# Will this change to a Trainium2 kernel pass its check?

The kernel runs 3 model parts in a row (persimmon, moonl, qwen317) on the 8 cores of one Trainium2 chip. It is written with Tile and Bass and kept as a source tree under src/, which a build step joins into one file. The check builds it, runs it in the instruction-level simulator with the race detector on, and compares the outputs with a reference. The source before the change passes.

## The change

~~~diff
--- a/src/common/places.py
+++ b/src/common/places.py
@@ -6,7 +6,7 @@
     "ident": _const(0, 256), "mask": _const(256, 256), "ones": _const(512, 256), "pick": _const(768, 32),
     "first_rows": _const(8096, 4096),
     "vec": _const(800, 480), "eps": (32 / 1024, 1280 / 1024, 1312 / 1024), "own16": _const(1344, 32), "own": _const(1376, 192),
-    "source": _const(9248, 96), "vec_rows": _const(1632, 256), "vec_raw": _const(1888, 32), "vec_down": _const(1920, 64), "same32": _const(9344, 256), "pick_i": _const(2848, 1152),
+    "source": _const(9248, 96), "vec_rows": _const(1632, 256), "vec_raw": _const(1888, 32), "vec_down": _const(1920, 64), "pick_i": _const(2848, 1152),
     "stats": (160 / 1024, *((2144 + 160 * i) / 1024 for i in range(4))),
     "rows": _const(4000, 4096),
     "x_own": _const(8096, 4096),
@@ -49,7 +49,7 @@
     "k_past": (4, A + 10, W + 106.5, W + 84, W + 110.5), "v_past": (16, W),
     "q_kT": (8, W + 16, A + 24), "q_w_qkv": (16, W + 60), "q_w_o": (8, W + 76),
     "q_x_own": (0.75, A + 9.25), "q_mine": (1 / 32, A + 9), "q_xT_own": (0.375, W + 119), "q_xT": _const(4000, 3072), "q_yT": (0.375, W + 119.5),
-    "q_sqT": (3, W + 121), "q_h": (1, W + 31), "q_hi": (1, W + 32), "q_lo": (1, W + 33), "q_part": (1, W + 35), "q_arrived": (8, W + 36), "q_y2": (1, W + 44), "q_one": (0.125, W + 45),
+    "q_sqT": (3, W + 121), "q_h": (4, W + 31), "q_part": (1, W + 35), "q_arrived": (8, W + 36), "q_y2": (1, W + 44), "q_one": (0.125, W + 45),
     "q_qk": (1, W + 45.125), "q_u": (1, W + 46.125), "q_t": (1, W + 28), "q_sq2": (1, W + 29), "q_qkv": (0.75, W + 30),
     "q_qm": (1, A + 10), "q_p": (1, A + 11), "q_pT": (1, A + 12), "q_dot": (0.5, A + 13), "q_fresh": (0.0625, A + 13.5),
     "q_mix": (0.1875, A + 13.625),
--- a/src/qwen317/heads.py
+++ b/src/qwen317/heads.py
@@ -3,18 +3,9 @@
 from src.common.types import ACT, ALU, BF, F32
 from src.qwen317 import config as c
 def project(ctx, plan):
-    plan.four = Banks(ctx, "q_qkv", [5]).next([c.ROWS, 4 * c.HEAD], F32)
+    ps = Banks(ctx, "q_qkv", [5]).next([c.ROWS, 4, c.HEAD], F32)
     for k in range(c.KT):
-        g = k % c.GROUPS
-        ctx.nc.tensor.matmul(plan.four[32 * g : 32 * g + 32, :], plan.h[:, k, :], plan.w_qkv[:, k, :], start=k < c.GROUPS,
-                             stop=k >= c.KT - c.GROUPS)
-def add_groups(ctx, plan):
-    nc, hi, lo = ctx.nc, *(ctx.tile(name, [c.ROWS, 4 * c.HEAD], BF) for name in ("q_hi", "q_lo"))
-    nc.scalar.copy(hi[:], plan.four[:])
-    nc.vector.tensor_tensor(lo[:], plan.four[:], hi[:], ALU.subtract)
-    ps = Banks(ctx, "q_qkv", [7]).next([c.ROWS, 4, c.HEAD], F32)
-    for n, half in enumerate((hi, lo)):
-        nc.tensor.matmul(ps[:].rearrange("p a c -> p (a c)"), plan.same[:], half[:], start=n == 0, stop=n == 1)
+        ctx.nc.tensor.matmul(ps[:], plan.h[:, k, :], plan.w_qkv[:, k, :], start=k == 0, stop=k == c.KT - 1)
     return ps
 def norm_and_turn(ctx, plan, ps):
     nc, one = ctx.nc, plan.one
--- a/src/qwen317/loads.py
+++ b/src/qwen317/loads.py
@@ -15,9 +15,11 @@
     ctx.stream.rows(plan.w_o, ctx.ins["qwen317_w_o"], order="(k p) c -> p k c")
 def cache(ctx, name):
     return ctx.ins[f"qwen317_{name}_past"].rearrange("b h (p s) e -> p b (h s) e", s=c.ST)
-def values(ctx, plan):
-    plan.v_past = ctx.tile("v_past", [P, c.BATCH, c.ST, c.HEAD], BF)
-    ctx.stream.load(plan.v_past, *((plan.v_past[:, b : b + 8], cache(ctx, "v")[:, b : b + 8]) for b in (0, 8)))
+def values(ctx, plan, half):
+    if half == 0:
+        plan.v_past = ctx.tile("v_past", [P, c.BATCH, c.ST, c.HEAD], BF)
+    some = slice(8 * half, 8 * half + 8)
+    ctx.stream.load(plan.v_past, (plan.v_past[:, some], cache(ctx, "v")[:, some]))
 def keys(ctx, quarter):
     k_past = ctx.tile("k_past", [P, 4, c.ST, c.HEAD], BF)
     ctx.stream.load(k_past, (k_past[:], cache(ctx, "k")[:, 4 * quarter : 4 * quarter + 4]))
@@ -48,10 +50,6 @@
     by_four = plan.own_row[:].rearrange("p (d e f) -> p d e f", d=2, f=4)
     for n in range(c.GROUPS):
         where(by_four[:, :, :, n], [[-16, 2], [-4, 4]], -33 * n, 1, ALU.not_equal, 1.0)
-    plan.same = ctx.tile("same32", [P, P], BF)
-    g.memset(plan.same[:], 0.0)
-    for n in range(1 - c.GROUPS, c.GROUPS):
-        where(plan.same[:], [[-1, P]], 32 * n, 1, ALU.not_equal, 1.0)
     g.memset(plan.head[:], 0.0)
     for n in range(c.ROWS // 16):
         block = ctx.tile("head_block", [P, 1], F32)
--- a/src/qwen317/take.py
+++ b/src/qwen317/take.py
@@ -27,12 +27,12 @@
     for r in range(CORES):
         nc.tensor.matmul(ps[:], ctx.const.ident[:], plan.xT[:, r, :], start=r == 0, stop=r == CORES - 1)
     y = ctx.tile("q_yT", [P, n], BF)
-    plan.h, plan.squares = ctx.tile("q_h", [P, c.KT, c.PAIR], BF), ctx.tile("q_sqT", [P, BLOCKS, c.ROWS], BF)
+    plan.h, plan.squares = ctx.tile("q_h", [P, c.KT, c.ROWS], BF), ctx.tile("q_sqT", [P, BLOCKS, c.ROWS], BF)
     by_block, times = (lambda tile: tile[:].rearrange("p (k b) -> p k b", b=c.BATCH)), c.ROWS // c.BATCH
     for k in range(c.KT):
         if k == 4:
             nc.vector.tensor_copy(y[:], ps[:])
-        values = by_block(ps if k < 4 else y)[:, k % BLOCKS, :].unsqueeze(1).broadcast_to([P, c.HEADS_A_KEY, c.BATCH])
+        values = by_block(ps if k < 4 else y)[:, k % BLOCKS, :].unsqueeze(1).broadcast_to([P, times, c.BATCH])
         nc.vector.tensor_scalar_mul(plan.h[:, k, :].rearrange("p (r b) -> p r b", b=c.BATCH), values, ctx.const.col("qwen317_g_a", k))
     nc.scalar.activation(plan.squares[:].rearrange("p k (r b) -> p k r b", b=c.BATCH),
                          by_block(y).unsqueeze(2).broadcast_to([P, BLOCKS, times, c.BATCH]), ACT.Square)
--- a/src/schedule.py
+++ b/src/schedule.py
@@ -90,8 +90,7 @@
     output.store(plan.hg_arrived)
     ctx.stage()
     q_loads.weights(ctx, after, "kv")
-    q_loads.values(ctx, after)
-    q_loads.output(ctx, after)
+    q_loads.values(ctx, after, 0)
     m_up.run(ctx, plan)
     ctx.stage()
 def moonl_ends_and_qwen(ctx, before, plan):
@@ -99,13 +98,16 @@
     m_down.begin(ctx, before)
     with ctx.tc.manual_schedule(engines=ENGINES):
         take.part(ctx, plan, before.hid_last, before.w_down)
+        ctx.stream.hold(plan.arrived)
+        q_loads.values(ctx, plan, 1)
+        q_loads.output(ctx, plan)
         out.prepare(ctx, plan)
         m_down.tile(ctx, before, 0)
         m_down.tile(ctx, before, 1)
         take.total(ctx, plan)
-        q_heads.project(ctx, plan)
+        ps = q_heads.project(ctx, plan)
         take.norm(ctx, plan)
-        q_heads.norm_and_turn(ctx, plan, q_heads.add_groups(ctx, plan))
+        q_heads.norm_and_turn(ctx, plan, ps)
         m_down.send(ctx, before, "m_down", (0, 1), ctx.trigger)
         m_down.tile(ctx, before, 4)
         m_down.send(ctx, before, "m_down_2", (4,))
@@ -118,8 +120,9 @@
         q_attention.softmax(ctx, plan, s)
         m_down.tile(ctx, before, 3, ("act",))
         m_down.send(ctx, before, "m_down_3", (2, 3))
-        m_down.collect(ctx, before, (4,))()
+        add = m_down.collect(ctx, before, (4,))
         q_attention.mix(ctx, plan)
+        add()
         out.begin(ctx, plan, before.y)
         out.send(ctx, plan, before.y)
         m_down.collect(ctx, before, (2, 3))()
~~~

## Review

The change drops the tiles same32, q_hi and q_lo, widens q_h to 4 KiB, and splits the v_past load across stages with a hold. Which tiles lie at which offsets in the placement table?

~~~text
$ cat -n src/common/places.py | sed -n '1,80p'
1	SBUF_KB = 207.5
2	W, A = 16.5, 145.0
3	def _const(byte, size):
4	    return (size / 1024, byte / 1024)
5	CONST = {
6	    "ident": _const(0, 256), "mask": _const(256, 256), "ones": _const(512, 256), "pick": _const(768, 32),
7	    "first_rows": _const(8096, 4096),
8	    "vec": _const(800, 480), "eps": (32 / 1024, 1280 / 1024, 1312 / 1024), "own16": _const(1344, 32), "own": _const(1376, 192),
9	    "source": _const(9248, 96), "vec_rows": _const(1632, 256), "vec_raw": _const(1888, 32), "vec_down": _const(1920, 64), "same32": _const(9344, 256), "pick_i": _const(2848, 1152),
10	    "stats": (160 / 1024, *((2144 + 160 * i) / 1024 for i in range(4))),
11	    "rows": _const(4000, 4096),
12	    "x_own": _const(8096, 4096),
13	    "q_raw": _const(8096, 1024), "own_row": _const(9120, 64), "head": _const(9184, 32), "head_block": _const(9216, 32),
14	    "table": _const(12192, 3072), "swing": _const(15264, 1536),
15	    "m_turn_k": _const(12192, 512), "m_turn_q": _const(12704, 512), "m_cs": _const(13216, 256),
16	    "q_table": _const(13472, 2048), "of_batch": _const(15520, 1024),
17	}
18	PERSIMMON = {
19	    "w_qk_in": (4, *(W + 24 + 4 * n for n in range(4))), "w_v_in": (4, W + 40, W + 44), "w_qkv": (24, W),
20	    "w_o": (16, *(W + 24 + 16 * a for a in range(4))),
21	    "w_up": (16, *(W + 88.5 + 16 * m for m in range(2))),
22	    "w_down": (8, W, W + 8, W + 16, W + 120.5),
23	    "h": (24, A), "b_qkv": (1.5, A + 59.5), "bias": (1.5, W + 124.5), "moments": (1 / 32, 1568 / 1024, 1600 / 1024, 2784 / 1024, 2816 / 1024), "b_col": (1, A + 57),
24	    "x_half": (2, W + 88.5, W + 90.5), "x": (4, *(W + 92.5 + 4 * i for i in range(5))), "n1": (4, *(W + 112.5 + 4 * i for i in range(3))),
25	    "qT": (6, A + 24), "kT": (3, A + 30), "v": (3, A + 33), "sq": (2, A + 36), "qn": (2, A + 38, A + 40), "turned": (1, A + 42, A + 43),
26	    "tmp": (2, A + 44), "p": (1.5, A + 47, A + 48.5, A + 50), "pT": (1.5, A + 51.5, A + 53, A + 54.5),
27	    "one": (1 / 32, *(A + 56 + i / 32 for i in range(15))), "mix_out": (3, A + 56.5), "mix_in": (3, A + 59.5),
28	    "cs": (0.375, A + 46), "gain_swap": (0.125, A + 46.375), "gains": (0.25, A + 46.5), "gain_row": (0.25, A + 46.75),
29	    "shift": (1 / 32, A + 56.5 - 1 / 32), "minus_mean": (1 / 32, A + 46.75), "unit": (0.1875, A + 46.5), "shift_row": (0.75, W + 126.5),
30	    "sq2": (3, A + 51), "x1_hi": (3, A + 56.5), "x1_lo": (3, A + 32), "mean2": (0.375, A + 45), "root2": (0.375, A + 45.375),
31	    "x1": (8, A + 24), "h2": (3, A + 36), "h2_all": (9, A, A + 3, A + 9, A + 15),
32	    "hid": (12, A + 39), "relu": (1.5, A + 51, A + 52.5, A + 54), "y0": (4, A + 51),
33	    "part": (6, A + 56, A + 32), "arrived": (6, *(A + 6 * a for a in range(4))),
34	}
35	MOONL = {
36	    "m_w_q": (54, W + 24), "m_w_kv": (10.5, W + 78),
37	    "m_w_lift": (18, W + 88.5), "m_w_kT": (9, W + 106.5),
38	    "m_w_o": (12, W, W + 12, A + 39),
39	    "m_w_gu": (24, W + 24), "m_w_down": (12, W + 48),
40	    "m_n1": (3, W + 115.5), "m_h": (2, W + 118.5), "m_lat_own": (1, W + 120.5), "m_lat": (5, A), "m_latT": (5, A + 5),
41	    "m_qT": (2, A + 10), "m_rot": (1.5, A + 12), "m_t1": (3, A + 13.5), "m_t2": (3, W + 121.5), "m_rotT": (1, W + 124.5),
42	    "m_qL": (5.75, A + 32), "m_p": (1.25, A + 56, A + 57.25, A + 58.5), "m_pT": (2, A + 18, A + 20), "m_mixL": (5.75, A + 24),
43	    "m_mixT": (2, A + 30), "m_one": (1 / 32, *(A + 55 + i / 32 for i in range(16))), "m_sq": (1, A + 38),
44	    "m_x3": (6, A + 32), "m_h3": (2, A), "m_sqT": (2, A + 2), "m_x3_hi": (2, A + 4), "m_x3_lo": (2, A + 6), "m_root": (0.5, A + 8), "m_h3_all": (7.5, W + 88.5, W + 91, W + 96),
45	    "m_hid": (5, A + 44), "m_hid_last": (0.125, A + 8.5), "m_th": (1.25, A + 10, A + 11.25), "m_gate": (1.25, A + 12.5, A + 13.75),
46	    "m_part": (3, W + 103.5, W + 88.5, A + 55, A + 58, W + 91.5), "m_arrived": (3, A, A + 3, A + 6, A + 16, A + 19), "m_y1": (3, W + 116),
47	}
48	QWEN = {
49	    "k_past": (4, A + 10, W + 106.5, W + 84, W + 110.5), "v_past": (16, W),
50	    "q_kT": (8, W + 16, A + 24), "q_w_qkv": (16, W + 60), "q_w_o": (8, W + 76),
51	    "q_x_own": (0.75, A + 9.25), "q_mine": (1 / 32, A + 9), "q_xT_own": (0.375, W + 119), "q_xT": _const(4000, 3072), "q_yT": (0.375, W + 119.5),
52	    "q_sqT": (3, W + 121), "q_h": (1, W + 31), "q_hi": (1, W + 32), "q_lo": (1, W + 33), "q_part": (1, W + 35), "q_arrived": (8, W + 36), "q_y2": (1, W + 44), "q_one": (0.125, W + 45),
53	    "q_qk": (1, W + 45.125), "q_u": (1, W + 46.125), "q_t": (1, W + 28), "q_sq2": (1, W + 29), "q_qkv": (0.75, W + 30),
54	    "q_qm": (1, A + 10), "q_p": (1, A + 11), "q_pT": (1, A + 12), "q_dot": (0.5, A + 13), "q_fresh": (0.0625, A + 13.5),
55	    "q_mix": (0.1875, A + 13.625),
56	}
57	PLACES = CONST | PERSIMMON | MOONL | QWEN
~~~

The table puts q_h at W+31, where 4 KiB ends at W+35, the start of q_part; m_w_gu (24 at W+24) covers the same range, and v_past (16 at W) meets m_w_o (12 at W and W+12). In which order does the schedule load and hold the tiles ahead of the changed lines?

~~~text
$ cat -n src/schedule.py | sed -n '1,80p'
1	from concourse import mybir
2	from src.common import exchange, warm
3	from src.common.arena import Banks
4	from src.common.types import ENGINES
5	from src.moonl import attention as m_attention
6	from src.moonl import down as m_down
7	from src.moonl import latent
8	from src.moonl import loads as m_loads
9	from src.moonl import oproj as m_oproj
10	from src.moonl import query
11	from src.moonl import up as m_up
12	from src.moonl.plan import Plan as Moonl
13	from src.persimmon import attention, down, heads, ln1, ln2, loads, oproj, up
14	from src.persimmon import config as p
15	from src.persimmon.plan import Plan as Persimmon
16	from src.qwen317 import attention as q_attention
17	from src.qwen317 import heads as q_heads
18	from src.qwen317 import loads as q_loads
19	from src.qwen317 import out, take
20	from src.qwen317.plan import Plan as Qwen
21	def persimmon(ctx, plan, after):
22	    loads.x(ctx, plan, (0,), 2)
23	    loads.x(ctx, plan, (1,))
24	    loads.vectors(ctx, plan)
25	    loads.qkv(ctx, plan)
26	    loads.x(ctx, plan, (2, 3, 4, 5))
27	    heads.load_rows(ctx, plan)
28	    ctx.const.first(ctx)
29	    loads.biases(ctx, plan)
30	    loads.own_rows(ctx, plan)
31	    ctx.const.load_later(ctx)
32	    loads.o(ctx, plan)
33	    attention.run(ctx, plan, oproj.begin(ctx, plan))
34	    loads.up(ctx, plan)
35	    loads.down(ctx, plan)
36	    ctx.stage()
37	    ctx.const.later(ctx)
38	    oproj.receive(ctx, plan)
39	    ln2.run(ctx, plan)
40	    ctx.stream.hold(plan.hg_arrived)
41	    m_loads.q(ctx, after)
42	    up.run(ctx, plan)
43	    m_loads.lift(ctx, after)
44	    ctx.stage()
45	    m_loads.tables(ctx, after)
46	    q_loads.masks(ctx, later := Qwen())
47	    q_loads.tables(ctx, later)
48	    finish = down.run(ctx, plan, lambda a: moonl_begins(ctx, plan, after, a), lambda a: load_ahead(ctx, plan, after, a))
49	    ctx.stage()
50	    return finish, later
51	def load_ahead(ctx, before, plan, a):
52	    if a:
53	        ctx.stream.hold(before.sent[a])
54	        m_loads.o(ctx, plan, a - 1)
55	    if a == 1:
56	        m_loads.turn_lift(ctx, plan)
57	def moonl_begins(ctx, before, plan, a):
58	    plan.y0 = before.y
59	    if a < latent.CHUNKS:
60	        latent.squares(ctx, plan, a)
61	    if a == latent.CHUNKS - 1:
62	        latent.norm(ctx, plan)
63	def moonl(ctx, plan, after, finish_before):
64	    latent.turn_own(ctx, plan)
65	    latent.project(ctx, plan)
66	    with ctx.tc.manual_schedule(engines={mybir.EngineType.PE}):
67	        query.run(ctx, plan, lambda: latent.turn_all(ctx, plan))
68	        finish_before()
69	    output = exchange.Publish(ctx, "0", 0, plan.y0, [(0, p.TILES)])
70	    output.send()
71	    ctx.stream.hold(plan.lat_arrived)
72	    keys = [q_loads.keys(ctx, quarter) for quarter in range(4)]
73	    m_loads.gate_up(ctx, plan)
74	    m_loads.down(ctx, plan)
75	    q_loads.weights(ctx, after, "q")
76	    m_attention.run(ctx, plan)
77	    m_attention.lift(ctx, plan)
78	    ctx.stage()
79	    m_oproj.run(ctx, plan)
80	    ctx.stage()
~~~

Where does the mixed stage with the new hold begin?

~~~text
$ cat -n src/schedule.py | sed -n '80,150p'
80	    ctx.stage()
81	    ring = Banks(ctx, "kT", [2, 3])
82	    for quarter in range(4):
83	        q_loads.turn_keys(ctx, after, quarter, keys[quarter], ring)
84	        if quarter == 0:
85	            m_oproj.residual(ctx, plan)
86	    ctx.stage()
87	    take.prepare(ctx, after, plan.x3_hi, plan.x3_lo)
88	    ctx.stage()
89	    ctx.stream.hold(plan.hg_arrived)
90	    output.store(plan.hg_arrived)
91	    ctx.stage()
92	    q_loads.weights(ctx, after, "kv")
93	    q_loads.values(ctx, after)
94	    q_loads.output(ctx, after)
95	    m_up.run(ctx, plan)
96	    ctx.stage()
97	def moonl_ends_and_qwen(ctx, before, plan):
98	    ctx.const.log_and_exp(ctx)
99	    m_down.begin(ctx, before)
100	    with ctx.tc.manual_schedule(engines=ENGINES):
101	        take.part(ctx, plan, before.hid_last, before.w_down)
102	        out.prepare(ctx, plan)
103	        m_down.tile(ctx, before, 0)
104	        m_down.tile(ctx, before, 1)
105	        take.total(ctx, plan)
106	        q_heads.project(ctx, plan)
107	        take.norm(ctx, plan)
108	        q_heads.norm_and_turn(ctx, plan, q_heads.add_groups(ctx, plan))
109	        m_down.send(ctx, before, "m_down", (0, 1), ctx.trigger)
110	        m_down.tile(ctx, before, 4)
111	        m_down.send(ctx, before, "m_down_2", (4,))
112	        q_attention.queries(ctx, plan)
113	        m_down.collect(ctx, before, (0, 1))()
114	        exchange.publish(ctx, "1_a", 1, before.y, [(0, 2)])
115	        ctx.stage()
116	        m_down.tile(ctx, before, 2, ("act",))
117	        s = q_attention.scores(ctx, plan)
118	        q_attention.softmax(ctx, plan, s)
119	        m_down.tile(ctx, before, 3, ("act",))
120	        m_down.send(ctx, before, "m_down_3", (2, 3))
121	        m_down.collect(ctx, before, (4,))()
122	        q_attention.mix(ctx, plan)
123	        out.begin(ctx, plan, before.y)
124	        out.send(ctx, plan, before.y)
125	        m_down.collect(ctx, before, (2, 3))()
126	        exchange.publish(ctx, "1_b", 1, before.y, [(2, 4)], direct=True)
127	        warm.pe(ctx, 4, before.w_down[:, 0, :512], 2)
128	        out.store(ctx, plan)
129	def run(ctx):
130	    first, second = Persimmon(), Moonl()
131	    finish, third = persimmon(ctx, first, second)
132	    moonl(ctx, second, third, finish)
133	    moonl_ends_and_qwen(ctx, second, third)
~~~

The projection now targets a three-dimensional view in bank 5 and keeps it until norm_and_turn, ahead of which no add_groups stands. How do Arena and Banks place tiles?

~~~text
$ cat -n src/common/arena.py | sed -n '1,60p'
1	from contextlib import ExitStack
2	from src.common.places import PLACES, SBUF_KB
3	KB = 1024
4	BANK = 2 * KB
5	SIZE = {"bfloat16": 2, "float32": 4}
6	class Arena:
7	    def __init__(self, tc):
8	        self.stack, self.count, self.turns = ExitStack(), 0, {}
9	        self.sb = self.stack.enter_context(tc.sbuf_pool(name="arena", bufs=1))
10	        self.ps = self.stack.enter_context(tc.psum_pool(name="banks", bufs=1))
11	    def _tag(self, name):
12	        self.count += 1
13	        return f"{name}_{self.count}"
14	    def tile(self, name, shape, dtype):
15	        size, *slots = PLACES[name]
16	        turn = self.turns[name] = self.turns.get(name, -1) + 1
17	        offset, need = int(slots[turn % len(slots)] * KB), SIZE[dtype.name]
18	        for n in shape[1:]:
19	            need *= n
20	        assert need <= size * KB and offset + need <= SBUF_KB * KB and offset % 32 == 0, (name, need, size, offset)
21	        return self.sb.tile(shape, dtype, name=name, tag=self._tag(name), offset=offset)
22	    def bank(self, name, shape, dtype, bank):
23	        return self.ps.tile(shape, dtype, name=name, tag=self._tag(name), offset=bank * BANK)
24	    def close(self):
25	        self.stack.close()
26	class Banks:
27	    def __init__(self, ctx, name, banks):
28	        self.mem, self.name, self.banks, self.turn = ctx.mem, name, list(banks), 0
29	    def next(self, shape, dtype):
30	        bank = self.banks[self.turn % len(self.banks)]
31	        self.turn += 1
32	        return self.mem.bank(self.name, shape, dtype, bank)
~~~

Which PSUM banks and which SBUF tiles do the MoonL down tiles claim?

~~~text
$ cat -n src/moonl/down.py | sed -n '1,70p'
1	from src.common import order, sums
2	from src.common.arena import Banks
3	from src.common.exchange import Exchange
4	from src.common.pipeline import Pipeline
5	from src.common.types import ALU, BF, F32, OWN, P
6	from src.moonl import config as c
7	def begin(ctx, plan):
8	    plan.arrived = {i: ctx.tile("m_arrived", [P, c.WIDTH], BF) for i in range(c.TILES)}
9	    plan.y, plan.parts = ctx.tile("m_y1", [c.MY_TOKENS, c.WIDTH], BF), {}
10	    plan.pipe, plan.ring, plan.sums = Pipeline(ctx, "m_down"), Banks(ctx, "m_down", (0, 2, 3)), Banks(ctx, "m_sum", [6, 7, 1])
11	def tile(ctx, plan, i, engines=("act", "dve")):
12	    nc, part = ctx.nc, ctx.tile("m_part", [P, c.WIDTH], BF)
13	    banks = [plan.ring.next([P, 512], F32) for _ in range(c.WIDTH // 512)]
14	    with plan.pipe.section() as s:
15	        for a, y in enumerate(banks):
16	            cols = slice(512 * a, 512 * a + 512)
17	            for k in range(c.HT):
18	                last = nc.tensor.matmul(y[:], plan.hid[:, k, i].rearrange("p r j -> p (r j)"), plan.w_down[:, k, cols],
19	                                        start=k == 0, stop=k == c.HT - 1)
20	            engine = engines[(a + i) % len(engines)]
21	            s.wait(engine, "full", s.add("full", last))
22	            s.add(engine, nc.scalar.mul(part[:, cols], y[:], 0.5) if engine == "act" else nc.vector.tensor_scalar_mul(part[:, cols], y[:], 0.5))
23	        s.finish([plan.hid, plan.w_down], "full")
24	        s.finish([part, *banks], "act", "dve")
25	    plan.parts[i] = part
26	def send(ctx, plan, stream, tiles, behind=None):
27	    with Exchange(ctx, [plan.arrived[i][:] for i in tiles], stream) as ex:
28	        for i in tiles:
29	            ex.scatter(plan.arrived[i][:], plan.parts[i][:], "R (S j) f -> S (R j) f", j=OWN)
30	            if behind is not None:
31	                order.behind(ctx, ex.trigger, behind, "the decode layer's rows go first")
32	def collect(ctx, plan, tiles):
33	    n, lo, hi = c.MY_TOKENS, 32 * (OWN * min(tiles) // 32), OWN * (max(tiles) + 1)
34	    ys = [plan.sums.next([n, 512], F32) for _ in range(c.WIDTH // 512)]
35	    for a, y in enumerate(ys):
36	        sums.groups(ctx, y, lambda i: plan.arrived[i][:, 512 * a : 512 * a + 512], tiles, False)
37	    def add():
38	        for a, y in enumerate(ys):
39	            cols = slice(512 * a, 512 * a + 512)
40	            ctx.nc.vector.tensor_tensor(plan.y[lo:hi, cols], y[lo:hi, :], plan.x3[lo:hi, cols], ALU.add)
41	    return add
~~~

What do the Qwen attention functions claim and read, above all v_past and the of_batch mask with its PAIR columns?

~~~text
$ cat -n src/qwen317/attention.py | sed -n '1,80p'
1	from src.common import evac
2	from src.common.arena import Banks
3	from src.common.types import ACT, ALU, AX, BF, F32, P
4	from src.qwen317 import config as c
5	def queries(ctx, plan):
6	    nc, one = ctx.nc, plan.one
7	    ps = Banks(ctx, "q_qT", [5]).next([P, c.ROWS], BF)
8	    nc.tensor.transpose(ps[:], plan.qkv[:, 0, :], ctx.const.ident[:])
9	    plan.qm, dot = ctx.tile("q_qm", [P, c.BATCH, c.PAIR], BF), ctx.tile("q_dot", [c.ROWS, c.HEAD], F32)
10	    nc.vector.tensor_tensor(plan.qm[:], ps[:, : c.PAIR].unsqueeze(1).broadcast_to([P, c.BATCH, c.PAIR]), plan.of_batch[:], ALU.mult)
11	    nc.vector.tensor_tensor(dot[:], plan.qkv[:, 0, :], plan.qkv[:, 1, :], ALU.mult)
12	    nc.vector.reduce_sum(one[:, 12:13], dot[:], axis=AX.X)
13	def scores(ctx, plan):
14	    s = Banks(ctx, "q_s", [4]).next([c.ROWS, c.PAST], F32)
15	    for b in range(c.BATCH):
16	        g = b % c.GROUPS
17	        ctx.nc.tensor.matmul(s[32 * g : 32 * g + 32, :], plan.qm[:, b, :], plan.kT[b // 8][:, b % 8, :], start=b < c.GROUPS,
18	                             stop=b >= c.BATCH - c.GROUPS)
19	    return s
20	def softmax(ctx, plan, s):
21	    nc, one = ctx.nc, plan.one
22	    plan.p, plan.fresh = ctx.tile("q_p", [c.ROWS, c.PAST], BF), ctx.tile("q_fresh", [c.ROWS, c.PAIR], BF)
23	    nc.vector.reduce_max(one[:, 13:14], s[:], axis=AX.X)
24	    nc.vector.tensor_scalar(one[:, 14:15], one[:, 13:14], one[:, 12:13], -1.0, ALU.max, ALU.mult)
25	    nc.scalar.activation(plan.p[:], s[:], ACT.Exp, bias=one[:, 14:15], scale=1.0, accum_out=one[:, 15:16])
26	    nc.scalar.activation(one[:, 16:17], one[:, 12:13], ACT.Exp, bias=one[:, 14:15], scale=1.0)
27	    nc.vector.tensor_tensor(one[:, 17:18], one[:, 15:16], one[:, 16:17], ALU.add)
28	    nc.vector.reciprocal(one[:, 18:19], one[:, 17:18])
29	    nc.vector.tensor_scalar_mul(plan.p[:], plan.p[:], one[:, 18:19])
30	    nc.vector.tensor_scalar(plan.fresh[:], plan.own_row[:], one[:, 16:17], one[:, 18:19], ALU.mult, ALU.mult)
31	def mix(ctx, plan):
32	    nc = ctx.nc
33	    ring, pT = Banks(ctx, "q_pT", [4, 1]), ctx.tile("q_pT", [P, c.ST, c.ROWS], BF)
34	    for k, on in ((0, "act"), (2, "dve")):
35	        ps = ring.next([P, 2, c.ROWS], BF)
36	        for a in range(2):
37	            nc.tensor.transpose(ps[:, a, :], plan.p[:, 128 * (k + a) : 128 * (k + a) + 128], ctx.const.ident[:])
38	        evac.copy(ctx, pT[:, k : k + 2, :], ps[:], on=on)
39	    out = Banks(ctx, "q_mix", [5]).next([P, 2, c.BATCH], F32)
40	    nc.tensor.matmul(out[:].rearrange("p d b -> p (d b)"), plan.qkv[:, 2, :], plan.fresh[:], start=True, stop=False)
41	    by_head = pT[:].rearrange("p k (g d b) -> p k g d b", g=c.GROUPS, d=2)
42	    for ks in ((0, 1), (2, 3)):
43	        for b in range(c.BATCH):
44	            for k in ks:
45	                nc.tensor.matmul(out[:, :, b], plan.v_past[:, b, k, :], by_head[:, k, b % c.GROUPS, :, b], start=False,
46	                                 stop=b == c.BATCH - 1 and k == c.ST - 1)
47	    plan.mix = ctx.tile("q_mix", [P, 5 * c.BATCH], BF)
48	    nc.gpsimd.memset(plan.mix[:], 0.0)
49	    evac.copy(ctx, plan.mix[:, 16:80].rearrange("p (d z b) -> p d z b", d=2, b=c.BATCH)[:, :, 0, :], out[:], on="act")
~~~

What are ROWS, PAIR, KT, GROUPS and BATCH, which fix the size of q_h?

~~~text
$ cat -n src/qwen317/config.py | sed -n '1,30p'
1	BATCH, WIDTH, HEAD, PAST, HEADS_A_KEY = 16, 2048, 128, 512, 2
2	BEFORE = 1536
3	EPS = 1e-6
4	SCALE = 0.088388348
5	KT = WIDTH // 128
6	ST = PAST // 128
7	GROUPS = 4
8	PAIR = HEADS_A_KEY * BATCH
9	ROWS = GROUPS * PAIR
10	SOURCE = 7
11	EIGHT = ("core_a", "core_b", "hbm")
12	SHARDS = {
13	    "qwen317_w_q": (None, EIGHT), "qwen317_w_k": (None, EIGHT), "qwen317_w_v": (None, EIGHT),
14	    "qwen317_k_past": (None, EIGHT, None, None), "qwen317_v_past": (None, EIGHT, None, None), "qwen317_w_o": (EIGHT, None),
15	}
~~~

ROWS is 4 * 32 = 128 and KT 16, so q_h needs 16 * 128 * 2 = 4096 bytes and fits. Deferred add reads bank 1 (ring 6, 7, 1) after mix claims bank 1 for q_pT. What do the docs say about an explicit offset, a release and manual_schedule?

~~~text
$ grep -rnE 'offset=|release|manual_schedule|deadlock' docs
(library or docs, not printed)
~~~

On which engines does evac.copy issue for the on argument, which fixes where add stands behind the copies of q_pT?

~~~text
$ cat -n src/common/evac.py | sed -n '1,30p'
1	from src.common.types import ACT, ALU
2	def copy(ctx, out, in_, scale=None, on=None):
3	    nc = ctx.nc
4	    act = ctx.turn() if on is None else on == "act"
5	    if act:
6	        if scale is None:
7	            nc.scalar.copy(out, in_)
8	        else:
9	            nc.scalar.mul(out, in_, scale)
10	    elif scale is None:
11	        nc.vector.tensor_copy(out, in_)
12	    else:
13	        nc.vector.tensor_scalar_mul(out, in_, scale)
14	def affine(ctx, out, in_, scale, bias, on=None):
15	    act = ctx.turn() if on is None else on == "act"
16	    if act:
17	        ctx.nc.scalar.activation(out, in_, ACT.Identity, bias=bias, scale=scale)
18	    else:
19	        ctx.nc.vector.tensor_scalar(out, in_, scale, bias, ALU.mult, ALU.add)
~~~

What are the widths and tile counts in MoonL, and which engines does ENGINES name?

~~~text
$ grep -rnE 'WIDTH.*=|^TILES|^ENGINES|^HT\b|^GROUP' src
src/qwen317/config.py:1:BATCH, WIDTH, HEAD, PAST, HEADS_A_KEY = 16, 2048, 128, 512, 2
src/qwen317/config.py:7:GROUPS = 4
src/moonl/config.py:2:TOKENS, WIDTH, HEADS, NOPE, ROT, LAT, HIDDEN = 640, 1536, 12, 128, 64, 384, 4096
src/moonl/config.py:6:TILES = TOKENS // 128
src/moonl/config.py:13:HT = MY_HIDDEN // 128
src/common/types.py:7:ENGINES = {mybir.EngineType.PE, mybir.EngineType.Activation, mybir.EngineType.DVE}
src/common/types.py:9:GROUP = [list(range(CORES))]
src/persimmon/config.py:2:TOKENS, WIDTH, HEADS, HEAD, HIDDEN = 768, 2048, 32, 64, 8192
src/persimmon/config.py:6:TILES = TOKENS // 128
src/persimmon/config.py:13:HT = MY_HIDDEN // 128
src/persimmon/up.py:5:GROUPS = ((0, 1, 2), (3,), (4,), (5,), (6,), (7,))
~~~

MoonL WIDTH is 1536, so one collect claims 1536 / 512 = 3 banks. The docs search pointed to docs/trainium-docs/programming-models/02-tile.md, lines 48 to 66 and 184 on. What must a first write on the bytes of an earlier tile wait for, when that tile has a reader written later?

~~~text
$ cat -n docs/trainium-docs/programming-models/02-tile.md | sed -n '44,68p'
(library or docs, not printed)
~~~

What does the region do when the order as written conflicts with a wait?

~~~text
$ cat -n docs/trainium-docs/programming-models/02-tile.md | sed -n '182,261p'
(library or docs, not printed)
~~~

02-tile.md line 206 covers a slot that is freed later on the same engine, and lines 48 and 58 the wait for a last use. The bank 1 cycle is closed by the lines read. The shape rule for the new projection stays open.

## Verdict

1. The change widens the projection, splits the v_past load behind a new hold, and defers the adds of collect((4,)) until after mix.
2. q_h: 16 * 128 * 2 = 4096 bytes, W+31 to W+35, where q_part begins; it fits. The projection stays in bank 5; the down ring uses 0, 2, 3, and q_qT claims 5 after norm_and_turn.
3. Bank 1: moonl/down.py line 10 gives the sums ring 6, 7, 1; WIDTH 1536 / 512 = 3 banks per collect, so the third y of collect((4,)) lies in bank 1. Its last reader is the DVE addition in add (line 40).
4. qwen317/attention.py line 33 gives q_pT banks 4 and 1; the second pair of PE transposes writes bank 1 and DVE copies it out (lines 34 to 38).
5. Before, add() stood ahead of mix and freed bank 1. Now it stands behind mix. manual_schedule fixes PE, Activation and DVE to written order (types.py line 7 lists three in the region by schedule.py line 100).
6. The transposes wait for add's last use of bank 1, add waits behind the DVE copy, and the copy waits for the transposes. By 02-tile.md, line 48 gives the wait for the last use and line 184 the written order per listed engine; together they likely end in a deadlock at build.
7. Open: the three-dimensional output against a two-dimensional operand in project, and the bytes and order of the held v_past and q_w_o loads. Both weigh less than step 6.

Forecast: deadlock.

## The check

~~~text
tile_stack_persimmon_moonl_qwen317.py: 46 modules, 1832 lines
E   concourse.bass_interp.DeadlockException: Deadlock detected!
E   Tile q_pT_5033 (needed by I-5034, InstMatmult from src/qwen317/attention.py:37) is waiting for a slot of tag 'q_pT_592' of pool 'banks' (bufs=1); live tiles on the bytes of that tag's free slots: m_sum_5024.
E   If tiles on the same bytes must be live at the same time, give one of them other bytes, for example with offset= or a larger ring window.
Core 0 deadlocked waiting for tile slot q_pT_5033 (space=PSUM, bytes=262144, tag=Some("q_pT_592_banks_98")) in I-5034
(cores stuck: [0]; every core's waits and its program are in check.log)
1 failed
~~~

## Finding the cause

The output confirmed the cycle: q_pT waits for m_sum on bank 1. Down tile 3 writes banks 0, 2 and 3 and is copied by ACT alone ahead of mix. Who in the last section stands on bank 0?

~~~text
$ grep -rnE 'def pe|bank\(|\[0\]\)|\(0, 2, 3\)' src
src/qwen317/take.py:8:    nc, mine = ctx.nc, ctx.mem.bank("q_mine", [P, 1], F32, 1)
src/qwen317/out.py:30:    y = Banks(ctx, "q_y2", [0]).next([P, HALF], F32)
src/moonl/latent.py:25:    ps = Banks(ctx, "m_kv", [0]).next([n, c.LAT + c.ROT], F32)
src/moonl/down.py:10:    plan.pipe, plan.ring, plan.sums = Pipeline(ctx, "m_down"), Banks(ctx, "m_down", (0, 2, 3)), Banks(ctx, "m_sum", [6, 7, 1])
src/moonl/oproj.py:9:    nc, n, y = ctx.nc, c.MY_TOKENS, ctx.mem.bank("m_x3T", [P, STEP, c.MY_TOKENS], F32, 4 + b)
src/moonl/oproj.py:21:    total, root = ctx.mem.bank("m_ss", [P, n], F32, 1), ctx.tile("m_root", [P, n], F32)
src/schedule.py:21:def persimmon(ctx, plan, after):
src/common/sums.py:7:        rows = slice(32 * g, min(32 * g + 32, y.shape[0]))
src/common/warm.py:4:def pe(ctx, count, values, bank=BANK):
src/common/arena.py:22:    def bank(self, name, shape, dtype, bank):
src/common/arena.py:32:        return self.mem.bank(self.name, shape, dtype, bank)
src/common/consts.py:56:        nc.vector.tensor_copy(self.cols(*LATER[0]), self.raw[:])
src/common/consts.py:57:        turned = ctx.mem.bank("vecT", [P, count + DOWN[1]], BF, 7)
src/common/norms.py:3:    rows = at or slice(0, in_.shape[0])
src/persimmon/ln2.py:14:    sums = [ctx.mem.bank("sum2", [P, n], F32, BANKS + k) for k in range(2)]
src/persimmon/ln2.py:31:            oproj.bank(ctx, plan, b)
src/persimmon/qkv.py:15:        self.ps = ctx.mem.bank("bias", [P, self.hi - self.lo, c.MY_COLS], F32, bank)
src/persimmon/heads.py:16:    turned, by_column = ctx.mem.bank("rows", [P, 16, count], BF, bank), rows.rearrange("r (p k) -> r k p", k=16)
src/persimmon/heads.py:23:    nc, wide = ctx.nc, ctx.mem.bank("gains", [P, 2, c.HEAD], F32, bank)
src/persimmon/oproj.py:18:    n, row = c.MY_TOKENS, ctx.mem.bank("shift", [1, c.MY_TOKENS], F32, bank)
src/persimmon/oproj.py:36:def bank(ctx, plan, b):
~~~

The grep gave q_y2 (out.py line 30) and the down ring as the bank 0 users of the last section; it did not show the bank of warm.pe, which runs after mix. Does moving the second q_pT tile to bank 0 break the cycle?

The message names the second q_pT tile, needed by the transpose on src/qwen317/attention.py line 37, and the live tile m_sum on the same bank. Banks for q_pT are 4 and 1 (line 33), and the m_sum ring is 6, 7, 1 (src/moonl/down.py line 10), so the third sum of collect((4,)) lies in bank 1. The change turned m_down.collect(ctx, before, (4,))() into add = ... with add() after q_attention.mix. Inside manual_schedule the DVE addition that last reads the sum now stands behind the DVE copy of the second q_pT tile. That copy needs the PE transposes, and these need bank 1 free. The three wait on each other for ever.

~~~diff
--- a/src/qwen317/attention.py
+++ b/src/qwen317/attention.py
@@ -30,7 +30,7 @@
     nc.vector.tensor_scalar(plan.fresh[:], plan.own_row[:], one[:, 16:17], one[:, 18:19], ALU.mult, ALU.mult)
 def mix(ctx, plan):
     nc = ctx.nc
-    ring, pT = Banks(ctx, "q_pT", [4, 1]), ctx.tile("q_pT", [P, c.ST, c.ROWS], BF)
+    ring, pT = Banks(ctx, "q_pT", [4, 0]), ctx.tile("q_pT", [P, c.ST, c.ROWS], BF)
     for k, on in ((0, "act"), (2, "dve")):
         ps = ring.next([P, 2, c.ROWS], BF)
         for a in range(2):
~~~

The build likely gets past the wait on bank 1, since the earlier tenant of bank 0 is a down tile whose ACT copies stand ahead of mix, and add keeps its late place. The check likely passes; the new projection's operand ranks were accepted as the build reached mix, and the held loads are the remaining doubt.

~~~text
tile_stack_persimmon_moonl_qwen317.py: 46 modules, 1832 lines
Relative error of output 0 in the simulator: 4.107e-03
Relative error of output 1 in the simulator: 5.480e-03
Relative error of output 2 in the simulator: 5.848e-03
1 passed
~~~

## Why

The change defers the additions of m_down.collect(ctx, before, (4,)) in src/schedule.py until after q_attention.mix. The third m_sum tile of that collect lies in PSUM bank 1 (ring 6, 7, 1 in src/moonl/down.py), and mix placed its second q_pT tile there too. In the manual_schedule region, the DVE addition that reads m_sum then stood behind the DVE copy of q_pT; that copy needed the PE transposes, and these needed the bank. Tile's scheduler stopped at the build, naming q_pT as waiting and m_sum as live. Moving only the second q_pT tile to bank 0, with the addition still late, passed.

In these runs, mix's second q_pT tile in bank 1 failed with the m_sum addition written after mix, while the addition before mix, or that tile in bank 0, held.

Read before the verdict: src/common/places.py:1-80, src/schedule.py:1-80, src/schedule.py:80-150, src/common/arena.py:1-60, src/moonl/down.py:1-70, src/qwen317/attention.py:1-80, src/qwen317/config.py:1-30, src/common/evac.py:1-30, docs/trainium-docs/programming-models/02-tile.md:44-68, docs/trainium-docs/programming-models/02-tile.md:182-261.
